# Will this change to a Trainium2 kernel pass its check?

The kernel runs 3 model parts in a row (bertl, olmo1, exaone) on the 8 cores of one Trainium2 chip. It is written with Tile and Bass and kept as a source tree under src/, which a build step joins into one file. The check builds it, runs it in the instruction-level simulator with the race detector on, and compares the outputs with a reference. The source before the change passes.

## The change

~~~diff
--- a/src/bertl/load.py
+++ b/src/bertl/load.py
@@ -14,6 +14,8 @@
         if j == TILES - 1:
             for n in "qkv":
                 cx.stream.load(f"b_w{n}", rows(ins[f"w_{n}"], KD), short=False)
+            columns_of(cx, cx.nc.sync, "qvec")
+    columns_of(cx, cx.nc.sync, "fvec")
 def o_weights(cx):
     ins = inputs(cx)
     blocks = ins["w_o"].rearrange("(r p) n -> r p n", p=P)
--- a/src/olmo1/plan.py
+++ b/src/olmo1/plan.py
@@ -9,10 +9,10 @@
 ROWS = 3 * OWN
 def buffers():
     out = [
-        bf("o_wlo", (KHALF, QKV), "start", "u1"),
-        bf("o_whi", (KHALF, QKV), "start", "u1"),
+        bf("o_wlo", (KHALF, QKV), "u0", "d1"),
+        bf("o_whi", (KHALF, QKV), "u0", "d1"),
         bf("o_wqkv", (KHALF, QKV), "u0", "qb"),
-        *ring(bf, "o_fold", 4, (QKV,), "u0", "u1"),
+        *ring(bf, "o_fold", 4, (QKV,), "u0", "d1"),
         *ring(bf, "o_wo", HEADS, (D,), "a1", "ab"),
         *[bf(f"o_wdown.{k}", (D,), ("qb", "ab")[k > 5], "db") for k in range(KF)],
         bf("o_vec16", (NVEC,), "start", "u0"),
--- a/src/schedule.py
+++ b/src/schedule.py
@@ -40,8 +40,7 @@
         drams = [d[:, :, :] for d in [*cx.y0, cx.y1]]
         stack.enter_context(exchange.opened(cx, inbox.SIZES, drams, SETS))
         stack.enter_context(tc.manual_schedule(engines=IN_ORDER))
-        first_layer(cx)
-        second_layer(cx)
+        second_layer(cx, first_layer(cx))
         both_last(cx)
 def loads(cx):
     yield from o_load.tables(cx)
@@ -61,13 +60,16 @@
         lead(cx.loads, s) if isinstance(s, int) else lead(s, 1)
 def first_layer(cx):
     scalar, vector = cx.nc.scalar.copy, cx.nc.vector.tensor_copy
-    for n in ("qvec", "fvec"):
-        b_load.columns_of(cx, cx.nc.scalar, n)
     act.want(cx, act.EXP)
     warm(cx, 7)
     consts.build(cx)
     cx.loads = loads(cx)
     b_load.first(cx)
+    b_load.o_weights(cx)
+    b_load.up_weights(cx)
+    o_load.vectors(cx, cx.nc.sync)
+    e_load.vectors(cx, cx.nc.sync)
+    b_load.down_weights(cx)
     cx.core = cx.nc.gpsimd.partition_id()
     b_load.residuals(cx, 0)
     b_load.residuals(cx, 1)
@@ -78,15 +80,8 @@
     lead(qkv0, 3)
     b_load.vectors(cx, "qvec", vector)
     drain(qkv0)
-    b_load.o_weights(cx)
-    b_load.up_weights(cx)
-    o_load.qkv_weights(cx, "lo")
-    o_load.vectors(cx, cx.nc.sync)
-    e_load.vectors(cx, cx.nc.sync)
     cx.enter("q1")
     weave(b_attention.run(cx, 0), b_qkv.run(cx, 1))
-    cx.stream.hold(cx.live["b_mix", 0])
-    b_load.down_weights(cx)
     cx.enter("a1")
     drain(b_attention.run(cx, 1))
     b_load.vectors(cx, "fvec", scalar)
@@ -97,6 +92,7 @@
     drain(project1, norm0)
     lead(norm1, 1)
     cx.stream.hold(cx.live["b_x1", 0])
+    o_load.qkv_weights(cx, "lo")
     o_load.qkv_weights(cx, "hi")
     warm(cx, 4, "sc")
     drain(norm1)
@@ -112,20 +108,19 @@
     down0 = b_ffn.down(cx, 0, ("dve", "act"))
     cx.stream.hold(cx.live["b_x1", 1])
     lead(cx.loads, 6)
-    drain(b_oproj.residual(cx, 1))
-    run_order(cx, [down0, fold, fold, down0, fold, fold, down0, fold])
-    drain(down0)
+    drain(b_oproj.residual(cx, 1), down0)
     cx.enter("u1")
     up1 = b_ffn.up(cx, 1)
-    run_order(cx, [up1, fold, up1, fold, up1, fold, up1])
-    drain(up1, fold)
+    run_order(cx, [up1, up1, up1, fold, up1, fold, fold])
     act.want(cx, act.EXP)
-def second_layer(cx):
+    return fold
+def second_layer(cx, fold):
     f0, n0 = b_finish.run(cx, 0), o_entry.norm(cx, 0)
     cx.enter("d1")
     d1 = b_ffn.down(cx, 1, ("act", "act"))
     cx.stream.hold(cx.live["b_sums", 0])
     run_order(cx, [f0, 4, d1, f0, d1, d1, n0])
+    drain(fold)
     warm(cx, 3, "sc")
     drain(d1, n0, o_load.turn_tables(cx))
     warm(cx, 3, "sc")
~~~

## Review

The change moves loads, lifetimes of the fold tiles and column reads. What does src/schedule.py show about the order of the first layer before the change?

~~~text
$ cat -n src/schedule.py | sed -n '1,80p'
1	from contextlib import ExitStack
2	from src.bertl import attention as b_attention
3	from src.bertl import ffn as b_ffn
4	from src.bertl import finish as b_finish
5	from src.bertl import load as b_load
6	from src.bertl import oproj as b_oproj
7	from src.bertl import plan as b_plan
8	from src.bertl import qkv as b_qkv
9	from src.common import act, consts, exchange, inbox
10	from src.common.context import Ctx
11	from src.common.dims import BF16, CORES, ENG
12	from src.common.matmul import warm
13	from src.common.order import drain, lead, some, weave
14	from src.exaone import attention as e_attention
15	from src.exaone import ffn as e_ffn
16	from src.exaone import keys as e_keys
17	from src.exaone import load as e_load
18	from src.exaone import oproj as e_oproj
19	from src.exaone import plan as e_plan
20	from src.exaone import qkv as e_qkv
21	from src.olmo1 import attention as o_attention
22	from src.olmo1 import entry as o_entry
23	from src.olmo1 import ffn as o_ffn
24	from src.olmo1 import finish as o_finish
25	from src.olmo1 import load as o_load
26	from src.olmo1 import norm as o_norm
27	from src.olmo1 import plan as o_plan
28	from src.olmo1.config import SLICES
29	STAGES = ["start", "q0", "q1", "a1", "u0", "d0", "u1", "d1", "qa", "qb", "ab", "ga", "da", "dk", "gb0", "gb1", "gb2", "gb3", "db", "tail"]
30	RINGS = {"mm": [0, 1, 2], "up": [0, 1, 2, 5], "ln": [3, 5], "pv": [5], "sc": [3, 4], "tp": [6, 7], "l3": [5, 6, 7], "sums": [3, 4, 6, 7]}
31	SETS = 36
32	IN_ORDER = {ENG.PE, ENG.Activation, ENG.DVE, ENG.Pool, ENG.SP}
33	def plan():
34	    return inbox.plan("start", "tail") + consts.plan("start", "tail") + b_plan.buffers() + o_plan.buffers() + e_plan.buffers()
35	def run(tc, ins, outs):
36	    with ExitStack() as stack:
37	        cx = Ctx(tc, ins, outs, stack, plan(), STAGES, RINGS)
38	        cx.y0 = [tc.nc.dram_tensor(f"y0_{s}", [CORES, 48, 1024], BF16) for s in range(2)]
39	        cx.y1 = tc.nc.dram_tensor("y1_0", [CORES, 16, 2048], BF16)
40	        drams = [d[:, :, :] for d in [*cx.y0, cx.y1]]
41	        stack.enter_context(exchange.opened(cx, inbox.SIZES, drams, SETS))
42	        stack.enter_context(tc.manual_schedule(engines=IN_ORDER))
43	        first_layer(cx)
44	        second_layer(cx)
45	        both_last(cx)
46	def loads(cx):
47	    yield from o_load.tables(cx)
48	    yield from o_load.o_weights(cx)
49	    for s in range(SLICES):
50	        yield from o_load.gate_weights(cx, s)
51	    yield from o_load.down_weights(cx)
52	    yield from e_load.past(cx, "k")
53	    yield from e_load.qkv_weights(cx)
54	    yield from e_load.past(cx, "v")
55	    yield from e_load.o_weights(cx)
56	    for n in ("gate", "up"):
57	        yield from e_load.gate_weights(cx, n)
58	    yield from e_load.down_weights(cx)
59	def run_order(cx, stages):
60	    for s in stages:
61	        lead(cx.loads, s) if isinstance(s, int) else lead(s, 1)
62	def first_layer(cx):
63	    scalar, vector = cx.nc.scalar.copy, cx.nc.vector.tensor_copy
64	    for n in ("qvec", "fvec"):
65	        b_load.columns_of(cx, cx.nc.scalar, n)
66	    act.want(cx, act.EXP)
67	    warm(cx, 7)
68	    consts.build(cx)
69	    cx.loads = loads(cx)
70	    b_load.first(cx)
71	    cx.core = cx.nc.gpsimd.partition_id()
72	    b_load.residuals(cx, 0)
73	    b_load.residuals(cx, 1)
74	    consts.build_mine(cx)
75	    o_load.constants(cx)
76	    cx.enter("q0")
77	    qkv0 = b_qkv.run(cx, 0)
78	    lead(qkv0, 3)
79	    b_load.vectors(cx, "qvec", vector)
80	    drain(qkv0)
~~~

The second half of the same file holds the moved fold steps. What order of fold, down0, up1 and second-layer steps does src/schedule.py have after line 80?

~~~text
$ cat -n src/schedule.py | sed -n '81,160p'
81	    b_load.o_weights(cx)
82	    b_load.up_weights(cx)
83	    o_load.qkv_weights(cx, "lo")
84	    o_load.vectors(cx, cx.nc.sync)
85	    e_load.vectors(cx, cx.nc.sync)
86	    cx.enter("q1")
87	    weave(b_attention.run(cx, 0), b_qkv.run(cx, 1))
88	    cx.stream.hold(cx.live["b_mix", 0])
89	    b_load.down_weights(cx)
90	    cx.enter("a1")
91	    drain(b_attention.run(cx, 1))
92	    b_load.vectors(cx, "fvec", scalar)
93	    drain(b_oproj.project(cx, 0))
94	    norm0, project1, norm1 = b_oproj.finish(cx, 0), b_oproj.project(cx, 1), b_oproj.finish(cx, 1)
95	    lead(norm0, 1)
96	    cx.enter("u0")
97	    drain(project1, norm0)
98	    lead(norm1, 1)
99	    cx.stream.hold(cx.live["b_x1", 0])
100	    o_load.qkv_weights(cx, "hi")
101	    warm(cx, 4, "sc")
102	    drain(norm1)
103	    e_load.tables(cx)
104	    e_load.constants(cx)
105	    fold = o_load.fold_qkv_weights(cx)
106	    scalar(cx.new("o_vec")[:], cx.t["o_vec16"][:])
107	    drain(b_oproj.residual(cx, 0))
108	    warm(cx, 4, "sc")
109	    up0 = b_ffn.up(cx, 0)
110	    drain(up0)
111	    cx.enter("d0")
112	    down0 = b_ffn.down(cx, 0, ("dve", "act"))
113	    cx.stream.hold(cx.live["b_x1", 1])
114	    lead(cx.loads, 6)
115	    drain(b_oproj.residual(cx, 1))
116	    run_order(cx, [down0, fold, fold, down0, fold, fold, down0, fold])
117	    drain(down0)
118	    cx.enter("u1")
119	    up1 = b_ffn.up(cx, 1)
120	    run_order(cx, [up1, fold, up1, fold, up1, fold, up1])
121	    drain(up1, fold)
122	    act.want(cx, act.EXP)
123	def second_layer(cx):
124	    f0, n0 = b_finish.run(cx, 0), o_entry.norm(cx, 0)
125	    cx.enter("d1")
126	    d1 = b_ffn.down(cx, 1, ("act", "act"))
127	    cx.stream.hold(cx.live["b_sums", 0])
128	    run_order(cx, [f0, 4, d1, f0, d1, d1, n0])
129	    warm(cx, 3, "sc")
130	    drain(d1, n0, o_load.turn_tables(cx))
131	    warm(cx, 3, "sc")
132	    cx.stream.hold(cx.live["o_n", 0])
133	    lead(cx.loads, 2)
134	    cx.enter("qa")
135	    qkv0 = o_entry.qkv(cx, 0)
136	    f1, n1 = b_finish.run(cx, 1), o_entry.norm(cx, 1)
137	    run_order(cx, [f1, f1, *[qkv0] * 6, n1, *[qkv0] * 6])
138	    warm(cx, 3, "pv")
139	    lead(n1, 1)
140	    drain(n1, qkv0)
141	    cx.enter("qb")
142	    a0 = o_attention.run(cx, (0,))
143	    drain(a0)
144	    cx.stream.hold(cx.live["o_n", 1])
145	    lead(cx.loads, 2)
146	    qkv1, norm0 = o_entry.qkv(cx, 1), o_norm.run(cx, 0)
147	    run_order(cx, [qkv1, 1, qkv1, 1, qkv1, qkv1, 1, qkv1, 1, qkv1, norm0, 1, norm0, qkv1, 1, qkv1, qkv1, 1, qkv1, qkv1, 1])
148	    drain(qkv1, norm0)
149	    lead(cx.loads, 2)
150	    cx.enter("ab")
151	    a123, g0 = o_attention.run(cx, (1, 2, 3)), o_ffn.gate(cx, 0, ["ab", "ga", "ga", "ga"])
152	    run_order(cx, [a123, a123, 1] * 3 + [a123, g0, a123, a123, g0, a123])
153	    drain(a123)
154	    run_order(cx, [g0, g0])
155	    cx.enter("ga")
156	    run_order(cx, [g0, 1] * 4 + [g0, g0, 1, g0, g0, 1])
157	    drain(g0)
158	def both_last(cx):
159	    n1, keys, down0 = o_norm.run(cx, 1), e_keys.turn(cx), o_ffn.down(cx, 0)
160	    act.want(cx, act.EXP)
~~~

The change adds two calls of columns_of in src/bertl/load.py. What do first and columns_of do?

~~~text
$ cat -n src/bertl/load.py | sed -n '1,80p'
1	from concourse import bass
2	from src.bertl.config import KD, KF, MINE, SEGMENTS, TILES
3	from src.bertl.plan import VEC
4	from src.common.consts import BIAS
5	from src.common.dims import CORES, OWN, P
6	from src.common.stream import columns, rows
7	def inputs(cx):
8	    return {k[6:]: v for k, v in cx.ins.items() if k.startswith("bertl_")}
9	def first(cx):
10	    ins = inputs(cx)
11	    tokens = ins["x"].rearrange("(j p) d -> j p d", p=P)
12	    for j in range(SEGMENTS * TILES):
13	        cx.stream.load(f"b_x.{j}", tokens[j], short=False)
14	        if j == TILES - 1:
15	            for n in "qkv":
16	                cx.stream.load(f"b_w{n}", rows(ins[f"w_{n}"], KD), short=False)
17	def o_weights(cx):
18	    ins = inputs(cx)
19	    blocks = ins["w_o"].rearrange("(r p) n -> r p n", p=P)
20	    cx.stream.load("b_wo", *[((slice(None), r), blocks[r]) for r in range(CORES)])
21	    for n in ("g_a", "b_a", "g_m", "b_m"):
22	        cx.stream.load("b_" + n.replace("_", ""), ins[n].partition_broadcast(MINE))
23	def up_weights(cx):
24	    cx.stream.load("b_wup", rows(inputs(cx)["w_up"], KD))
25	def down_weights(cx):
26	    cx.stream.load("b_wdown", rows(inputs(cx)["w_down"], KF))
27	def columns_of(cx, queue, n):
28	    names = {"qvec": ("b_q", "b_k", "b_v"), "fvec": ("b_up", "g_a", "b_a")}[n]
29	    columns(cx, queue, f"b_{n}16", VEC, {v: inputs(cx)[v] for v in names})
30	def vectors(cx, n, copy):
31	    copy(cx.new(f"b_{n}")[:], cx.t[f"b_{n}16"][:])
32	def residuals(cx, s):
33	    ins = inputs(cx)
34	    by_core = ins["x"].rearrange("(j c i) d -> j c i d", c=CORES, i=OWN)
35	    own, x1, queue = cx.new(f"b_xown.{s}"), cx.new(f"b_x1.{s}"), cx.nc.gpsimd
36	    for tile, n in ((own, "b_o"), (x1, "b_down")):
37	        queue.memset(tile[:], 0.0)
38	        queue.dma_start(out=tile[BIAS : BIAS + 1, :], in_=ins[n].unsqueeze(0))
39	    for j in range(TILES):
40	        src = by_core[s * TILES + j, bass.ds(cx.core, 1), :, :].squeeze(0)
41	        queue.dma_start(out=own[OWN * j : OWN * (j + 1), :], in_=src)
~~~

The change extends o_wlo, o_whi and o_fold to d1. Which buffers does src/olmo1/plan.py list, with which first and last phases?

~~~text
$ cat -n src/olmo1/plan.py | sed -n '1,80p'
1	from src.common import norms
2	from src.common.arena import bf, f32, ring
3	from src.common.dims import CORES, OWN, P
4	from src.olmo1.config import D, E, GROUPS, HALF, HEADS, KD, KF, KHALF, QKV, SLICES, T, TILES, own
5	VEC = {"lo": 0, "hi": KHALF, "g_m": 2 * KHALF}
6	NVEC = 2 * KHALF + KD
7	NORMED = ("in_n", "in_s0")
8	NORMED_PARTS = (1, 2)
9	ROWS = 3 * OWN
10	def buffers():
11	    out = [
12	        bf("o_wlo", (KHALF, QKV), "start", "u1"),
13	        bf("o_whi", (KHALF, QKV), "start", "u1"),
14	        bf("o_wqkv", (KHALF, QKV), "u0", "qb"),
15	        *ring(bf, "o_fold", 4, (QKV,), "u0", "u1"),
16	        *ring(bf, "o_wo", HEADS, (D,), "a1", "ab"),
17	        *[bf(f"o_wdown.{k}", (D,), ("qb", "ab")[k > 5], "db") for k in range(KF)],
18	        bf("o_vec16", (NVEC,), "start", "u0"),
19	        f32("o_vec", (NVEC,), "q0", "gb0"),
20	        bf("o_turn16", (2, TILES, E // 2), "a1", "d1"),
21	        *[bf(f"o_{n}", (T,), "d1", "qb") for n in ("cos", "sin")],
22	        bf("o_swap", (P,), "start", "qb"),
23	        bf("o_mask", (P,), "start", "ab"),
24	        *ring(bf, "o_raw", 6, (3 * P,), "qa", "qb"),
25	        *[x for n in ("o_turn", "o_scaled") for x in ring(bf, n, 2, (3 * P,), "qa", "qb")],
26	        bf("o_qT", (HEADS, T), "qa", "ab"),
27	        bf("o_kT", (HEADS, T), "qa", "ab"),
28	        bf("o_v", (TILES, HEADS * P), "qa", "ab"),
29	        *[x for n in ("o_raw_p", "o_p") for x in ring(bf, n, 3, (T,), "qb", "ab")],
30	        *ring(f32, "o_col", 4, (3,), "qb", "ab"),
31	        *ring(bf, "o_pT", 3, (TILES, P), "qb", "ab"),
32	        *ring(bf, "o_mix", 2, (HEADS, P), "qb", "ab"),
33	        *ring(bf, "o_part", 8, (512,), "qb", "ab"),
34	        *ring(bf, "o_sum", 5, (512,), "da", "db"),
35	        bf("o_rows", (3, 512), "gb3", "tail"),
36	        *ring(bf, "o_y1", 3, (512,), "gb1", "tail"),
37	        *ring(bf, "o_act", 3, (3 * P,), "ab", "gb3"),
38	    ]
39	    for s in range(SLICES):
40	        out += [x for n in "gu" for x in ring(bf, f"o_w{n}.{s}", 2, (KHALF, KF * P // SLICES), ("d0", "d0", "d1", "qa")[s], f"gb{s}")]
41	    for g, (q, n, f, d) in enumerate((("d1", "qb", "ga", "da"), ("qa", "ab", "gb0", "db"))):
42	        out += [
43	            *norms.plan(f"o_n1.{g}", ROWS, 2, q, q),
44	            bf(f"o_n.{g}", (HALF,), q, "qa", ROWS),
45	            bf(f"o_nT.{g}", (KHALF, own(g)), q, "qb"),
46	            *norms.plan(f"o_n2.{g}", own(g), 4, n, f),
47	            bf(f"o_m.{g}", (D,), n, "da" if g else f, own(g)),
48	            bf(f"o_x16.{g}", (D,), n, "gb3" if g else "da", own(g)),
49	            bf(f"o_hT.{g}", (KD, own(g)), n, f),
50	            bf(f"o_hid.{g}", (KF, len(GROUPS[g]) * P), f if g else "ab", d),
51	        ]
52	    return out
53	def normed_in(cx, g, part):
54	    n = CORES * KHALF * own(g) // NORMED_PARTS[g]
55	    tile = cx.t[NORMED[g]]
56	    return tile[:, part * n : (part + 1) * n].rearrange("p (r k t) -> p r k t", r=CORES, k=KHALF // NORMED_PARTS[g])
57	def normed_block(cx, g, k):
58	    part, k = divmod(k, KHALF // NORMED_PARTS[g])
59	    return normed_in(cx, g, part)[:, :, k, :]
60	def hidden_tiles(cx, g):
61	    return [cx.t[n] for n in (("in_n",), ("in_s0", "in_s1"))[g]]
62	def hidden_in(cx, g, k):
63	    tiles = hidden_tiles(cx, g)
64	    per = KD // len(tiles)
65	    view = tiles[k // per].rearrange("p (r k t) -> p r k t", r=CORES, k=per)
66	    return view[:, :, k % per, :]
67	def y1_in(cx, j):
68	    return cx.t[("in_s0", "in_s1", "in_n")[j - 1]][:, :D]
69	def part_in(cx, j):
70	    return cx.t["in_b"][:, j * D : (j + 1) * D]
~~~

The fold generator is now drained in d1. Which tiles, ring slots and engines does fold_qkv_weights in src/olmo1/load.py use?

~~~text
$ cat -n src/olmo1/load.py | sed -n '1,57p'
1	from src.common.consts import diagonal
2	from src.common.dims import ACT, ALU, P
3	from src.common.stream import columns, pieces, rows
4	from src.olmo1.config import E, HALF, HEADS, KD, KF, KHALF, SLICES, TILES
5	from src.olmo1.plan import VEC
6	def constants(cx):
7	    g = cx.nc.gpsimd
8	    swap, mask = cx.new("o_swap"), cx.new("o_mask")
9	    g.memset(swap[:], 0.0)
10	    diagonal(g, swap[:], P, base=-E // 2, fill=-1.0)
11	    diagonal(g, swap[:], P, base=E // 2)
12	    g.memset(mask[:], 0.0)
13	    g.affine_select(out=mask[:], in_=mask[:], compare_op=ALU.is_ge, fill=-1e30, base=0, pattern=[[-1, P]], channel_multiplier=1)
14	def tables(cx):
15	    parts = [((slice(None), i), cx.ins[f"olmo1_{n}"].rearrange("(p j) e -> p j e", j=TILES)) for i, n in enumerate(("cos", "sin"))]
16	    cx.stream.load("o_turn16", *parts)
17	    yield
18	def turn_tables(cx):
19	    nc = cx.nc
20	    for i, n in enumerate(("cos", "sin")):
21	        src, dst = cx.t["o_turn16"], cx.new(f"o_{n}")
22	        bank = cx.bank("tp", [P, TILES, P], dtype=src.dtype)
23	        for j in range(TILES):
24	            for h in (0, E // 2):
25	                nc.tensor.transpose(bank[h : h + E // 2, j, :], src[:, i, j, :], cx.t["ident"][:])
26	        nc.scalar.copy(dst.rearrange("e (p j) -> e j p", j=TILES), bank[:])
27	        yield
28	def vectors(cx, queue):
29	    g_a = cx.ins["olmo1_g_a"]
30	    columns(cx, queue, "o_vec16", VEC, {"lo": g_a[:HALF], "hi": g_a[HALF:], "g_m": cx.ins["olmo1_g_m"]})
31	def qkv_weights(cx, half):
32	    first, parts = {"lo": 0, "hi": HALF}[half], []
33	    for q, n in enumerate("qkv"):
34	        at = (slice(None), slice(None), slice(q * HEADS * E, (q + 1) * HEADS * E))
35	        parts.append((at, rows(cx.ins[f"olmo1_w_{n}"][first : first + HALF, :], KHALF)))
36	    cx.stream.load(f"o_w{half}", *parts)
37	def fold_qkv_weights(cx):
38	    nc, t, out = cx.nc, cx.t, cx.new("o_wqkv")
39	    for k in range(KHALF):
40	        a, b = cx.arena.slot("o_fold"), cx.arena.slot("o_fold")
41	        lo, hi = (t["o_vec"][:, VEC[n] + k : VEC[n] + k + 1] for n in ("lo", "hi"))
42	        nc.scalar.activation(a[:], t["o_whi"][:, k, :], ACT.Copy, scale=hi)
43	        nc.vector.tensor_scalar(b[:], t["o_wlo"][:, k, :], lo, None, ALU.mult)
44	        nc.vector.tensor_tensor(out[:, k, :], a[:], b[:], ALU.add)
45	        yield
46	def o_weights(cx):
47	    yield from by_block(cx, "o_wo", "olmo1_w_o", range(HEADS))
48	def gate_weights(cx, s):
49	    wide = KF * P // SLICES
50	    for n, name in (("g", "olmo1_w_gate"), ("u", "olmo1_w_up")):
51	        src = rows(cx.ins[name][:, s * wide : (s + 1) * wide], KD)
52	        yield from pieces(cx, f"o_w{n}.{s}", [src[:, k : k + KHALF] for k in (0, KHALF)])
53	def down_weights(cx):
54	    yield from by_block(cx, "o_wdown", "olmo1_w_down", range(KF))
55	def by_block(cx, name, weight, blocks):
56	    src = cx.ins[weight].rearrange("(k p) n -> k p n", p=P)
57	    yield from pieces(cx, name, [src[k] for k in blocks])
~~~

The span of o_fold, o_wlo, o_whi is clear, and fold uses ACT and DVE with four o_fold slots; first issues TILES x SEGMENTS + 3 loads. What are SEGMENTS, TILES, KD, KF, D and N in src/bertl/config.py?

~~~text
$ cat -n src/bertl/config.py | sed -n '1,19p'
1	from src.common.dims import ALL, DIE, MATES, OWN, P
2	T, D, F = 768, 1024, 4096
3	SEGMENTS = 2
4	N = T // SEGMENTS
5	TILES = N // P
6	MINE = TILES * OWN
7	HERE = DIE * MINE
8	E = 64
9	SCALE = 0.125
10	EPS = 1e-5
11	KD = D // P
12	KF = F // DIE // P
13	HALF = D // 2
14	PARTS = 2
15	SPEC = {
16	    "bertl_w_q": (None, ALL), "bertl_w_k": (None, ALL), "bertl_w_v": (None, ALL),
17	    "bertl_b_q": (ALL,), "bertl_b_k": (ALL,), "bertl_b_v": (ALL,),
18	    "bertl_w_up": (None, MATES), "bertl_b_up": (MATES,), "bertl_w_down": (MATES, None),
19	}
~~~

The steps of up1 and down0 are now ordered differently against fold. Which tiles, banks and engines do up and down in src/bertl/ffn.py touch at each step?

~~~text
$ cat -n src/bertl/ffn.py | sed -n '1,54p'
1	from src.bertl.config import HALF, HERE, KD, KF, OWN, PARTS
2	from src.bertl.plan import VEC, part_in, x1_in
3	from src.common.act import GELU, activation, want
4	from src.common.dims import ACT, DIE, P
5	from src.common.matmul import accumulate
6	def up(cx, s):
7	    t, hid = cx.t, cx.new(f"b_hid.{s}")
8	    w = t["b_wup"].rearrange("p k (m f) -> p k f m", f=KF)
9	    banks = [cx.bank("up", [P, 2, HERE]) for _ in range(KF // 2)]
10	    per = KD // PARTS
11	    for part in range(PARTS):
12	        x1 = x1_in(cx, s, part)
13	        for b, bank in enumerate(banks):
14	            fs = (2 * b, 2 * b + 1)
15	            sums = []
16	            for i, f in enumerate(fs):
17	                how = dict(first=part + i == 0, last=(part, i) == (PARTS - 1, 1))
18	                sums.append((bank[:, i, :], [(w[:, part * per + k, f, :], x1[:, :, k, :]) for k in range(per)], how))
19	            if part < PARTS - 1:
20	                for out, pairs, how in sums:
21	                    accumulate(cx, out, pairs, **how)
22	            else:
23	                want(cx, GELU)
24	                evacuate = lambda bank: [gelu(cx, hid, f, bank) for f in fs][-1]
25	                cx.pipe.sums("up", "act", bank, sums, evacuate, [t["b_wup"], t[f"in_s{s}"]], [hid, t["b_fvec"]])
26	                yield
27	        if part < PARTS - 1:
28	            yield
29	def gelu(cx, hid, f, bank):
30	    bias = cx.t["b_fvec"][:, VEC["b_up"] + f : VEC["b_up"] + f + 1]
31	    by_tile = hid[:, f, :].rearrange("p (j q i) -> p q j i", q=DIE, i=OWN)
32	    return activation(cx, by_tile, bank[:, f % 2, :].rearrange("p (q j i) -> p q j i", q=DIE, i=OWN), ACT.Gelu_apprx_tanh, bias=bias)
33	def down(cx, s, engines):
34	    t, sums = cx.t, cx.ex.set()
35	    hid, w = t[f"b_hid.{s}"], t["b_wdown"]
36	    halves = [slice(n * HALF, (n + 1) * HALF) for n in range(2)]
37	    pair, last = part_in(cx, s)
38	    part = cx.arena.slot("b_part")
39	    for n, at in enumerate(halves):
40	        pairs = [(hid[:, f, :P], w[:, f, at]) for f in range(KF)]
41	        cx.pipe.copy("down", engines[n], cx.bank("mm", [P, HALF]), pairs, part[:, at], [hid, w], part)
42	        yield
43	    third, bank = cx.arena.slot("b_last"), cx.bank("mm", [P, HALF])
44	    below = [slice(n * DIE * OWN, (n + 1) * DIE * OWN) for n in range(2)]
45	    each = [(bank[below[n], :], [(hid[:, f, P:], w[:, f, halves[n]]) for f in range(KF)], {}) for n in range(2)]
46	    copy = {"act": cx.nc.scalar.copy, "dve": cx.nc.vector.tensor_copy}[engines[0]]
47	    cx.pipe.sums("down", engines[0], bank, each, lambda b: copy(third[:], b[:]), [hid, w], [third])
48	    row = lambda q, n=0: slice(n * DIE * OWN + OWN * q, n * DIE * OWN + OWN * (q + 1))
49	    two = lambda q: [(pair[row(q, j), :], part[row(q, j), :]) for j in range(2)]
50	    one = lambda q: [(last[row(q), halves[n]], third[row(q, n), :]) for n in range(2)]
51	    cx.ex.mates((sums, two), (sums, one))
52	    sums.close()
53	    cx.live["b_sums", s] = sums.arrival
54	    yield
~~~

ffn.py lines 10 to 28 with KF 8 give up five yields, one after part 0 and four for the banks of part 1, while the changed run_order advances up1 four times and drain(up1) is gone. How does src/common/pipe.py issue the last bank's sums and the copy?

~~~text
$ cat -n src/common/pipe.py | sed -n '1,20p'
1	from src.common.matmul import accumulate
2	class Pipe:
3	    def __init__(self, cx):
4	        self.cx, alloc, nc = cx, cx.tc.alloc_semaphore, cx.nc
5	        self.engines = {e: (q, alloc(f"pipe_pe_{e}"), alloc(f"pipe_{e}")) for e, q in (("act", nc.scalar), ("dve", nc.vector))}
6	    def run(self, name, engine, bank, pairs, evacuate, operands, results, **how):
7	        self.sums(name, engine, bank, [(bank[:], pairs, how)], evacuate, operands, results)
8	    def sums(self, name, engine, bank, sums, evacuate, operands, results):
9	        queue, pe, copied = self.engines[engine]
10	        done = {(pe, 1): [t[:] for t in operands], (copied, 1): [t[:] for t in (bank, *results)]}
11	        with self.cx.tc.tile_critical(name=name, done=done) as section:
12	            for out, pairs, how in sums:
13	                last = accumulate(self.cx, out, pairs, section=True, **how)
14	            last.then_inc(pe, 1)
15	            queue.wait_ge(pe, 1)
16	            evacuate(bank).then_inc(copied, 1)
17	        self.cx.last_pe = section
18	    def copy(self, name, engine, bank, pairs, out, operands, result):
19	        copy = self.cx.nc.scalar.copy if engine == "act" else self.cx.nc.vector.tensor_copy
20	        self.run(name, engine, bank, pairs, lambda b: copy(out, b[:]), operands, [result])
~~~

b_hid.1 would then keep columns f 6 and 7 unwritten by GELU. Which lines of src mention b_hid or up1, so that the complete list of writers and users is known?

~~~text
$ grep -rnE 'b_hid|up1|b_ffn\.|def sums' src
src/bertl/plan.py:35:            bf(f"b_hid.{s}", (KF, HERE), u, d),
src/bertl/ffn.py:7:    t, hid = cx.t, cx.new(f"b_hid.{s}")
src/bertl/ffn.py:35:    hid, w = t[f"b_hid.{s}"], t["b_wdown"]
src/schedule.py:109:    up0 = b_ffn.up(cx, 0)
src/schedule.py:112:    down0 = b_ffn.down(cx, 0, ("dve", "act"))
src/schedule.py:119:    up1 = b_ffn.up(cx, 1)
src/schedule.py:120:    run_order(cx, [up1, fold, up1, fold, up1, fold, up1])
src/schedule.py:121:    drain(up1, fold)
src/schedule.py:126:    d1 = b_ffn.down(cx, 1, ("act", "act"))
src/common/pipe.py:8:    def sums(self, name, engine, bank, sums, evacuate, operands, results):
~~~

Pipe.sums issues matmuls and the evacuation inside the step itself, and the grep over src shows no other writer of b_hid.1 than up. So the fourth bank of up1 has its part 0 matmuls and no closing one. Does src/bertl/finish.py take a PSUM bank of role ln or pv before down of segment 1 reads b_hid.1?

~~~text
$ cat -n src/bertl/finish.py | sed -n '1,29p'
1	from src.bertl.config import EPS, HALF, MINE, TILES
2	from src.bertl.plan import part_in
3	from src.common.consts import fold_mates
4	from src.common.dims import CORES, OWN
5	from src.common.matmul import accumulate_chunks, side_by_side
6	from src.common.norms import Layer
7	def run(cx, s):
8	    t = cx.t
9	    norm, banks = Layer(cx, f"b_n2.{s}"), side_by_side(cx, "ln", MINE, 2)
10	    halves = [slice(n * HALF, (n + 1) * HALF) for n in range(2)]
11	    steps = [(t["resid"][:], lambda n: t[f"b_x1.{s}"][:, halves[n]])]
12	    steps += [(w, lambda n, sums=sums: sums[:, halves[n]]) for w, sums in zip(fold_mates(cx), part_in(cx, s))]
13	    accumulate_chunks(cx, banks, steps)
14	    for bank in banks:
15	        norm.feed(bank)
16	    yield
17	    norm.close(EPS)
18	    z, y0 = cx.new(f"b_z.{s}"), cx.new(f"b_y0.{s}")
19	    for at, bank in zip(halves, banks):
20	        norm.centre(z[:, at], bank, t["b_gm"][:, at])
21	    for at in halves:
22	        norm.scale(y0[:, at], z[:, at], t["b_bm"][:, at])
23	    yield
24	def output(cx, s):
25	    cx.ex.gather(cx.y0[s][:, :, :], cx.t[f"b_y0.{s}"][:], "R p n -> S R p n")
26	def store(cx, s):
27	    out = cx.outs[0].rearrange("(s j r i) n -> s j r i n", s=2, r=CORES, i=OWN)
28	    for j in range(TILES):
29	        cx.nc.sync.dma_start(out=out[s, j], in_=cx.y0[s][:, OWN * j : OWN * (j + 1), :])
~~~

One matter that decides the name of the result is how a read of never-written bytes inside a partly written tile is treated. Which lines of tile_rust.pyi, bass.py or the simulator stubs mention such a read?

~~~text
$ grep -rnE '[Uu]ninit|unwritten|never written|group is still open|skip_group_check: ' lib/concourse
(library or docs, not printed)
~~~

finish.py line 9 takes one bank of ring ln, [3, 5]; bass_interp_rust.pyi lines 461 to 463 say that, with check_uninitialized_reads on (its default), reading unwritten bytes, or bytes whose last writer was another tensor, raises. Which lines of src take banks of role ln, pv or up, to decide whether f0 meets the unclosed group of bank 5 before d1 reads b_hid.1?

~~~text
$ grep -rnE '"ln"|"pv"|"up"|"l3"|side_by_side\(' src
src/olmo1/norm.py:15:        banks = side_by_side(cx, ("tp", "sums")[g], rows, per, banks=2)
src/olmo1/attention.py:28:            live[i] = cx.bank("pv", [P, HEADS, P])
src/olmo1/entry.py:35:        banks = [cx.bank(("mm", "up")[g], [P, width]) for _ in "qkv"]
src/bertl/finish.py:9:    norm, banks = Layer(cx, f"b_n2.{s}"), side_by_side(cx, "ln", MINE, 2)
src/bertl/attention.py:10:    mix, out = cx.new(f"b_mix.{s}"), cx.bank("pv", [P, N])
src/bertl/ffn.py:9:    banks = [cx.bank("up", [P, 2, HERE]) for _ in range(KF // 2)]
src/bertl/ffn.py:25:                cx.pipe.sums("up", "act", bank, sums, evacuate, [t["b_wup"], t[f"in_s{s}"]], [hid, t["b_fvec"]])
src/bertl/oproj.py:8:    cx.live["b_ln", s] = norm, banks = Layer(cx, f"b_n1.{s}"), side_by_side(cx, "up", MINE, 2, banks=2)
src/schedule.py:30:RINGS = {"mm": [0, 1, 2], "up": [0, 1, 2, 5], "ln": [3, 5], "pv": [5], "sc": [3, 4], "tp": [6, 7], "l3": [5, 6, 7], "sums": [3, 4, 6, 7]}
src/schedule.py:56:    for n in ("gate", "up"):
src/schedule.py:138:    warm(cx, 3, "pv")
src/common/matmul.py:9:def side_by_side(cx, role, rows, chunks, banks=1):
src/exaone/sums.py:16:    bank = cx.bank("l3", [P, QUARTER])
src/exaone/sums.py:35:    bank = cx.bank("l3", [P, KD, B])
src/exaone/sums.py:46:    ms = cx.bank("l3", [P, B])
src/exaone/attention.py:35:    sums = cx.bank("l3", [P, BG])
src/exaone/attention.py:38:    out = cx.bank("l3", [P, B // 2, G])
src/exaone/attention.py:68:    turned = cx.bank("l3", [BG, P], dtype=m16.dtype)
src/exaone/attention.py:73:    bank = cx.bank("l3", [B, G])
src/exaone/ffn.py:9:    banks = [cx.bank("l3", [P, KF, B]) for _ in range(2)]
src/exaone/ffn.py:30:        bank = cx.bank("l3", [B, per, KD])
src/exaone/qkv.py:11:    tiles, sums = cx.bank("l3", [P, QKV]), cx.new("e_qkv4")
src/exaone/qkv.py:17:    bank = cx.bank("l3", [B, QKV])
src/exaone/qkv.py:40:    bank = cx.bank("l3", [P, G, B], dtype=BF16)
~~~

The grep shows that finish.py line 9 is the complete list of takers of ring ln, so f0 takes its first entry, bank 3, and does not meet bank 5, which up1 leaves open. The arena total and the packing of it stay uncomputed and open. Does the check report the read of b_hid.1 by down of segment 1?

## Verdict

1. The change moves loads to stage start, keeps o_wlo, o_whi and o_fold to d1, drains fold in d1, and rewrites the u1 steps.
2. Spans: o_vec16 begins at start; o_wlo and o_whi are loaded after enter("u0"). The packed total was not computed and the queue order on SP was not followed against every wait; both stay open, likely harmless.
3. Fold reads o_wlo, o_whi and o_fold in d1, inside their new spans.
4. Heaviest risk: ffn.up has KF = 4096/4/128 = 8, so four banks. It yields once after part 0 and once per bank of part 1, five steps. Before, run_order advanced up1 four times and drain(up1, fold) ran the fifth. Now run_order advances it four times and no drain of up1 remains.
5. The fifth step issues the closing matmuls and the two GELU writes for f 6 and 7. Pipe.sums defers nothing, and src has no other writer of b_hid.1.
6. ffn.down(cx, 1) in d1 reads hid[:, f] for all eight f, so it reads bytes of b_hid.1 that were not written. With check_uninitialized_reads on, its default, such a read raises according to bass_interp_rust.pyi.
7. The open group of bank 5 does not fire first: finish.py takes ring ln's first bank, 3, and down takes mm banks 0 to 2.

Forecast: bad read.

## The check

~~~text
tile_stack_bertl_olmo1_exaone.py: 41 modules, 1770 lines
E   concourse.bass_interp.WorkerFailure: Worker process crashed during simulation: 4 (exit code 1), 6 (exit code 1)
E   Worker 4 raised RuntimeError: Attempt to read data for sbuf tensor b_hid.1_4107 (id: 124) accessed memory that's uninitialized [len(self.mem_ids) = 376]
E   caused by RuntimeError: in instruction I-4247: OpDebugInfo(OpDebugInfoData { op_name: None, tensorizer_id: None, filename: Some("tile_stack_bertl_olmo1_exaone.py"), lineno: Some(136), bass_funcname: Some("common_matmul__accumulate"), kernel_name: Some("test_tile_stack_bertl_olmo1_exaone:timed_kernel"), 
E   (The other workers' errors are in this exception's `raised`, and on stderr.)
1 failed
~~~

## Finding the cause

The check names an uninitialized read of sbuf tensor b_hid.1 in a matmul of accumulate, raised by worker 4 (worker 6 crashed too, its error is not printed), so the missing fifth step of up1 is the likely cause. What do the changed lines of src/schedule.py from u0 to the drain of fold now read, and does any later line advance up1?

~~~text
$ cat -n src/schedule.py | sed -n '86,136p'
86	    drain(b_attention.run(cx, 1))
87	    b_load.vectors(cx, "fvec", scalar)
88	    drain(b_oproj.project(cx, 0))
89	    norm0, project1, norm1 = b_oproj.finish(cx, 0), b_oproj.project(cx, 1), b_oproj.finish(cx, 1)
90	    lead(norm0, 1)
91	    cx.enter("u0")
92	    drain(project1, norm0)
93	    lead(norm1, 1)
94	    cx.stream.hold(cx.live["b_x1", 0])
95	    o_load.qkv_weights(cx, "lo")
96	    o_load.qkv_weights(cx, "hi")
97	    warm(cx, 4, "sc")
98	    drain(norm1)
99	    e_load.tables(cx)
100	    e_load.constants(cx)
101	    fold = o_load.fold_qkv_weights(cx)
102	    scalar(cx.new("o_vec")[:], cx.t["o_vec16"][:])
103	    drain(b_oproj.residual(cx, 0))
104	    warm(cx, 4, "sc")
105	    up0 = b_ffn.up(cx, 0)
106	    drain(up0)
107	    cx.enter("d0")
108	    down0 = b_ffn.down(cx, 0, ("dve", "act"))
109	    cx.stream.hold(cx.live["b_x1", 1])
110	    lead(cx.loads, 6)
111	    drain(b_oproj.residual(cx, 1), down0)
112	    cx.enter("u1")
113	    up1 = b_ffn.up(cx, 1)
114	    run_order(cx, [up1, up1, up1, fold, up1, fold, fold])
115	    act.want(cx, act.EXP)
116	    return fold
117	def second_layer(cx, fold):
118	    f0, n0 = b_finish.run(cx, 0), o_entry.norm(cx, 0)
119	    cx.enter("d1")
120	    d1 = b_ffn.down(cx, 1, ("act", "act"))
121	    cx.stream.hold(cx.live["b_sums", 0])
122	    run_order(cx, [f0, 4, d1, f0, d1, d1, n0])
123	    drain(fold)
124	    warm(cx, 3, "sc")
125	    drain(d1, n0, o_load.turn_tables(cx))
126	    warm(cx, 3, "sc")
127	    cx.stream.hold(cx.live["o_n", 0])
128	    lead(cx.loads, 2)
129	    cx.enter("qa")
130	    qkv0 = o_entry.qkv(cx, 0)
131	    f1, n1 = b_finish.run(cx, 1), o_entry.norm(cx, 1)
132	    run_order(cx, [f1, f1, *[qkv0] * 6, n1, *[qkv0] * 6])
133	    warm(cx, 3, "pv")
134	    lead(n1, 1)
135	    drain(n1, qkv0)
136	    cx.enter("qb")
~~~

The lines show that no statement advances up1 after line 114, so the fifth step is missing in the changed source; lines 117 to 123 drain only fold in d1. Does one more up1 step in the list of line 114, before the last fold step, remove the uninitialized read?

The message names an uninitialized read of sbuf tensor b_hid.1, in a matmul that common_matmul accumulate issued. ffn.up with KF 8 has four banks and yields five times: once after part 0 and once for each bank of part 1. Line 114 of src/schedule.py lists up1 four times, and the change deleted drain(up1, fold), which ran the fifth step. So the closing matmuls of the fourth bank and the two GELU writes for f 6 and 7 of b_hid.1 are never issued. In d1 ffn.down(cx, 1) multiplies hid[:, f] for all eight f and reads those bytes. The drain of fold moved to line 123 on purpose; the loss of the drain of up1 came with it.

~~~diff
--- a/src/schedule.py
+++ b/src/schedule.py
@@ -111,7 +111,7 @@
     drain(b_oproj.residual(cx, 1), down0)
     cx.enter("u1")
     up1 = b_ffn.up(cx, 1)
-    run_order(cx, [up1, up1, up1, fold, up1, fold, fold])
+    run_order(cx, [up1, up1, up1, fold, up1, fold, up1, fold])
     act.want(cx, act.EXP)
     return fold
 def second_layer(cx, fold):
~~~

The fifth step of up1 writes f 6 and 7 of b_hid.1 before down of segment 1 reads them, and fold still ends in d1. The kernel likely passes; what remains open is an order or placement fault of the moved loads behind the first error.

~~~text
tile_stack_bertl_olmo1_exaone.py: 41 modules, 1770 lines
Relative error of output 0 in the simulator: 4.140e-03
Relative error of output 1 in the simulator: 7.398e-03
Relative error of output 2 in the simulator: 1.047e-02
1 passed
~~~

## Why

In src/bertl/ffn.py, up yields five times for a segment: once after part 0 and once for each of four banks in part 1. The changed run_order in src/schedule.py still advances up1 four times, but drain(up1, fold), which ran the fifth step, is gone. The closing matmuls of the fourth bank and the GELU writes of f 6 and 7 into b_hid.1 are never issued, while down of segment 1 multiplies all eight f. The check stopped at an uninitialized read of b_hid.1 in accumulate. The patch only added one up1 entry before the last fold entry, and the check passed, which isolates the missing step.

Here the source that advanced up1 four times failed, and those that ran its fifth step, by a list entry or by a drain, passed.

Read before the verdict: src/schedule.py:1-80, src/schedule.py:81-160, src/bertl/load.py:1-80, src/olmo1/plan.py:1-80, src/olmo1/load.py:1-57, src/bertl/config.py:1-19, src/bertl/ffn.py:1-54, src/common/pipe.py:1-20, src/bertl/finish.py:1-29.
